# Will this change to a Trainium2 kernel pass its check?

The kernel runs 3 model parts in a row (loftr, citri, dsdec) on the 8 cores of one Trainium2 chip. It is written with Tile and Bass and kept as a source tree under src/, which a build step joins into one file. The check builds it, runs it in the instruction-level simulator with the race detector on, and compares the outputs with a reference. The source before the change passes.

## The change

~~~diff
--- a/src/citri/config.py
+++ b/src/citri/config.py
@@ -3,5 +3,5 @@
 FIRST = 1
 CONV_N = 139
 NEXT = slice(117, 128, 2)
-VEC = dict(taps=0, g_a=88, b_a=96, b_up=104, b_down=120, b_sq=128, b_ex=129, ls=137)
+VEC = dict(taps=0, g_a=88, b_a=96, b_up=104, b_down=112, b_sq=120, b_ex=121, ls=129)
 
--- a/src/citri/ffn.py
+++ b/src/citri/ffn.py
@@ -1,43 +1,65 @@
 from src.citri.config import VEC
-from src.citri.load import PIECES, WDOWN, WUP
-from src.common import stream
+from src.citri.load import WDOWN, WUP
+from src.common import exchange, stream
 from src.common.ops import AF, OP
-def up(k, n):
+HALF = 16
+def pair(k, n, up, down):
+    a = k.a
+    exchange.to_partner(k, k.credit, ((k.dve, n.dve, a.h3p[:], a.h3[:], k.pair[0]), (k.act, down + 4, a.precv[:, 0:4, :], a.c2q[:, 0:4, :], k.pair[1]),
+                                      (k.act, down + 8, a.precv[:, 4:8, :], a.c2q[:, 4:8, :], k.pair[2])))
+def up(k, n, own):
     nc, a = k.nc, k.a
-    for o in range(16):
+    x, hid, width = (a.h3, a.hid2, 129) if own else (a.h3p, a.hidp, 128)
+    if not own:
+        nc.tensor.wait_ge(k.pair[0], HALF)
+    for o in range(8):
         out = a.f32(o % 4)
+        if o >= 4 or not own:
+            nc.tensor.wait_ge(k.act, n.act + o - 3)
+        for i in range(8):
+            if o == 0 and own:
+                nc.tensor.wait_ge(k.dve, n.dve - 7 + i)
+                if i % 4 == 0:
+                    stream.wait(nc.tensor, k, WUP + i // 4)
+            ins = nc.tensor.matmul(out[:, 0:width], a.wup[:, i, o * 128:o * 128 + 128], x[:, i, 0:width], start=i == 0, stop=i == 7)
+        ins.then_inc(k.pe, 1)
+        if own:
+            at = VEC["b_up"] + o
+            nc.vector.wait_ge(k.pe, n.pe + o + 1)
+            nc.vector.tensor_tensor(a.gb2[:, o:o + 1], out[:, 128:129], a.vc2[:, at:at + 1], OP.add).then_inc(k.dve, 1)
+            nc.scalar.wait_ge(k.dve, n.dve + o + 1)
+        nc.scalar.wait_ge(k.pe, n.pe + o + 1)
+        nc.scalar.activation(out=hid[:, o, :], in_=out[:, 0:128], func=AF.Gelu_apprx_tanh, bias=a.gb2[:, o:o + 1]).then_inc(k.act, 1)
+    return n._replace(pe=n.pe + 8, act=n.act + 8, dve=n.dve + (8 if own else 0))
+def partial(k, n):
+    nc, a = k.nc, k.a
+    nc.tensor.wait_ge(k.dve, n.dve)
+    stream.wait(nc.tensor, k, WDOWN)
+    for o in range(8):
+        out = a.f32(4 + o % 4)[:, 0:128]
         if o >= 4:
             nc.tensor.wait_ge(k.act, n.act + o - 3)
         for i in range(8):
             if o == 0:
-                nc.tensor.wait_ge(k.dve, n.dve - 7 + i)
-                if i % 2 == 0:
-                    stream.wait(nc.tensor, k, WUP + i // 2)
-            ins = nc.tensor.matmul(out[:, 0:129], a.wup[:, i, o * 128:o * 128 + 128], a.h3[:, i, :], start=i == 0, stop=i == 7)
+                nc.tensor.wait_ge(k.act, n.act - 7 + i)
+            ins = nc.tensor.matmul(out, a.wdown[:, i, o * 128:o * 128 + 128], a.hidp[:, i, :], start=i == 0, stop=i == 7)
         ins.then_inc(k.pe, 1)
-        at = VEC["b_up"] + o
-        nc.vector.wait_ge(k.pe, n.pe + o + 1)
-        nc.vector.tensor_tensor(a.gb2[:, o:o + 1], out[:, 128:129], a.vc2[:, at:at + 1], OP.add).then_inc(k.dve, 1)
-        nc.scalar.wait_ge(k.dve, n.dve + o + 1)
-        nc.scalar.activation(out=a.hid2[:, o, :], in_=out[:, 0:128], func=AF.Gelu_apprx_tanh, bias=a.gb2[:, o:o + 1]).then_inc(k.act, 1)
-    return n._replace(pe=n.pe + 16, act=n.act + 16, dve=n.dve + 16)
+        nc.scalar.wait_ge(k.pe, n.pe + o + 1)
+        nc.scalar.copy(a.c2q[:, o, :], out).then_inc(k.act, 1)
+    return n._replace(pe=n.pe + 8, act=n.act + 8)
 def down(k, n):
     nc, a = k.nc, k.a
-    nc.tensor.wait_ge(k.dve, n.dve)
+    nc.tensor.wait_ge(k.act, n.act - 8)
     for o in range(8):
-        out = a.f32(4 + o % 4)[:, 0:128]
+        out = a.f32(o % 4)[:, 0:128]
         if o >= 4:
-            nc.tensor.wait_ge(k.act, n.act + o - 3)
-        for i in range(16):
-            if o == 0:
-                nc.tensor.wait_ge(k.act, n.act - 15 + i)
-                for p, (lo, hi) in enumerate(PIECES):
-                    if i == lo:
-                        stream.wait(nc.tensor, k, WDOWN[p])
-            ins = nc.tensor.matmul(out, a.wdown[:, i, o * 128:o * 128 + 128], a.hid2[:, i, :], start=i == 0, stop=i == 15)
+            nc.tensor.wait_ge(k.dve, n.dve + o - 3)
+        for i in range(8):
+            ins = nc.tensor.matmul(out, a.wdown[:, i, o * 128:o * 128 + 128], a.hid2[:, i, :], start=i == 0, stop=i == 7)
         ins.then_inc(k.pe, 1)
-        nc.scalar.wait_ge(k.pe, n.pe + o + 1)
+        nc.vector.wait_ge(k.pair[1 + o // 4], HALF)
+        nc.vector.wait_ge(k.pe, n.pe + o + 1)
         bias = a.vc2[:, VEC["b_down"] + o:VEC["b_down"] + o + 1]
-        nc.scalar.activation(out=a.yT[:, o, :], in_=out, func=AF.Identity, bias=bias, accum_out=a.ysum[:, o:o + 1]).then_inc(k.act, 1)
-    return n._replace(pe=n.pe + 8, act=n.act + 8)
+        nc.vector.scalar_tensor_tensor(a.yT[:, o, :], out, bias, a.precv[:, o, :], OP.add, OP.add, accum_out=a.ysum[:, o:o + 1]).then_inc(k.dve, 1)
+    return n._replace(pe=n.pe + 8, dve=n.dve + 8)
 
--- a/src/citri/gate.py
+++ b/src/citri/gate.py
@@ -6,9 +6,9 @@
     nc, a = k.nc, k.a
     nc.gpsimd.wait_ge(k.pool, n.pool)
     nc.gpsimd.tensor_copy(a.e2s[:, 48:72].rearrange("p (b c) -> p b c", b=4), a.y0o[:, :, NEXT]).then_inc(mark, 1)
-    nc.gpsimd.wait_ge(k.act, n.act)
+    nc.gpsimd.wait_ge(k.dve, n.dve)
     nc.gpsimd.tensor_copy(a.e2s[:, 0:48].rearrange("p (b c) -> p b c", b=8), a.yT[:, :, NEXT]).then_inc(mark, 1)
-    nc.vector.wait_ge(k.act, n.act)
+    nc.vector.wait_ge(k.dve, n.dve)
     nc.vector.tensor_copy(a.ysb[:], a.ysum[:]).then_inc(k.dve, 1)
     stream.wait(nc.tensor, k, WSQ)
     nc.tensor.wait_ge(k.dve, n.dve + 1)
--- a/src/citri/load.py
+++ b/src/citri/load.py
@@ -1,13 +1,10 @@
 from src.common import consts, stream
-WUP, WDOWN, WSQ, WEX = 4, (8, 9, 12, 13), 10, 11
-PIECES = ((0, 6), (6, 8), (8, 12), (12, 16))
-def second(k, counts):
+WUP, WDOWN, WSQ, WEX = 4, 6, 7, 8
+def second(k, o):
     a, ins = k.a, k.ins
     up, down = (ins[f"citri_w_{v}0"].rearrange("(b p) c -> p b c", p=128) for v in ("up", "down"))
-    ups = [(a.wup[:, 2 * i:2 * i + 2, :], up[:, 2 * i:2 * i + 2, :], ()) for i in range(4)]
-    downs = [(a.wdown[:, lo:hi, :], down[:, lo:hi, :], ((k.pe, at),)) for (lo, hi), at in zip(PIECES, counts)]
-    squeeze = [(a.wsq[:], ins["citri_w_sq0"].rearrange("(b p) c -> p b c", p=128), ()), (a.wex[:], ins["citri_w_ex0"][:, :], ())]
-    return ups + downs[:2] + squeeze + downs[2:]
+    return [*((a.wup[:, 4 * i:4 * i + 4, :], up[:, 4 * i:4 * i + 4, :], ()) for i in range(2)), (a.wdown[:], down, ((k.pe, o),)),
+            (a.wsq[:], ins["citri_w_sq0"].rearrange("(b p) c -> p b c", p=128), ()), (a.wex[:], ins["citri_w_ex0"][:, :], ())]
 def vectors(k):
     consts.rows(k.nc.sync, k.small[1], k.a.vr2, [k.ins["citri_taps0"]])
     consts.rows(k.nc.sync, k.small[2], k.a.vr2b, [k.ins["citri_" + v] for v in ("g_a0", "b_a0", "b_up0", "b_down0", "b_sq0", "b_ex0", "ls0")])
@@ -17,8 +14,8 @@
     return consts.turn(k, n, k.a.vr2, 88, 7, k.a.vc2[:, 0:88])
 def columns(k, n):
     k.nc.tensor.wait_ge(k.small[2], 112)
-    n = consts.turn(k, n, k.a.vr2b, 57, 2, k.a.vc2[:, 88:145])
+    n = consts.turn(k, n, k.a.vr2b, 49, 2, k.a.vc2[:, 88:137])
     k.nc.scalar.wait_ge(k.act, n.act)
-    k.nc.scalar.mul(k.a.gl[:, 0, :], k.a.vc2[:, 137:145], 0.5).then_inc(k.act, 1)
+    k.nc.scalar.mul(k.a.gl[:, 0, :], k.a.vc2[:, 129:137], 0.5).then_inc(k.act, 1)
     return n._replace(act=n.act + 1)
 
--- a/src/common/arena.py
+++ b/src/common/arena.py
@@ -25,8 +25,8 @@
 ]
 KEEP = [("y0c", [128, 4, 182], BF), ("y0o", [128, 4, 160], BF), ("y0r", [128, 2, 512], BF)]
 ACT2 = [
-    ("ub", [128, 8, 128], BF), ("c2", [128, 8, 128], BF), ("c2q", [128, 8, 128], BF), ("mu2", [128, 128], F32), ("rs3", [128, 128], F32), ("h3", [128, 8, 129], BF), ("gb2", [128, 16], F32),
-    ("hid2", [128, 16, 128], BF), ("yT", [128, 8, 128], BF), ("ysum", [128, 8], F32), ("ysb", [128, 8], BF),
+    ("ub", [128, 8, 128], BF), ("c2", [128, 8, 128], BF), ("c2q", [128, 8, 128], BF), ("mu2", [128, 128], F32), ("rs3", [128, 128], F32), ("h3", [128, 8, 129], BF), ("gb2", [128, 8], F32), ("h3p", [128, 8, 129], BF),
+    ("hid2", [128, 8, 128], BF), ("hidp", [128, 8, 128], BF), ("precv", [128, 8, 128], BF), ("yT", [128, 8, 128], BF), ("ysum", [128, 8], F32), ("ysb", [128, 8], BF),
     ("e2s", [128, 73], BF), ("e2r", [128, 8, 73], BF), ("sq", [128, 4], F32), ("sqb", [128, 1], BF), ("gl", [128, 3, 8], F32),
     ("y1T", [128, 8, 128], BF), ("y1r", [128, 1024], BF),
 ]
@@ -42,12 +42,14 @@
     ("xn", [128, 16, 48], F32), ("xnq", [128, 16, 48], BF), ("xg2", [128, 16, 48], BF), ("r4", [128, 48], F32),
     ("gt", [128, 3, 48], F32), ("tt", [128, 3, 48], F32), ("ut", [128, 3, 48], F32), ("hid3", [128, 3, 48], BF), ("fs", [128, 96], BF),
 ]
-W1 = [("wk", [128, 4, 512], BF), ("wv", [128, 4, 512], BF), ("wq", [128, 4, 512], BF), ("wo", [128, 4, 512], BF),
-      ("wmup", [128, 4, 1024], BF), ("wmdown", [128, 8, 512], BF)]
-W1B = [("wdown", [128, 16, 1024], BF)]
-W1C = [("wgate", [128, 16, 384], BF), ("wupg", [128, 16, 384], BF)]
-W2 = [("wup", [128, 8, 2048], BF)]
-W2B = [*((f"wuv{b}", [128, 2048], BF) for b in range(4)), ("wo3", [128, 16, 256], BF), ("hidall", [128, 8, 144], BF), ("fall", [128, 8, 96], BF)]
+W1 = [("wk", [128, 4, 512], BF), ("wv", [128, 4, 512], BF), ("wq", [128, 4, 512], BF), ("wo", [128, 4, 512], BF)]
+W1B = [("wdown", [128, 8, 1024], BF)]
+W1C = [("wo3", [128, 16, 256], BF), ("hidall", [128, 8, 144], BF), ("fall", [128, 8, 96], BF)]
+W2 = [("wmup", [128, 4, 1024], BF), ("wmdown", [128, 8, 512], BF)]
+W2B = [("wgate", [128, 16, 384], BF)]
+W3 = [("wup", [128, 8, 1024], BF)]
+W3B = [(f"wuv{b}", [128, 2048], BF) for b in range(4)]
+W4 = [("wupg", [128, 16, 384], BF)]
 DIAG = [("diag", [128, 8, 11, 128], BF)]
 DIAGB = [("latT", [128, 6, 4, 513], BF)]
 OWN = [("wq3", [128, 16, 384], BF), ("wsq", [128, 8, 128], BF), ("wex", [128, 1024], BF), *((f"lat{b}", [128, 4, 512], BF) for b in range(6)), ("rot", [128, 6, 4, 64], BF),
@@ -71,6 +73,9 @@
     put("w1c", d, W1C, e - d)
     f = put("w2", e, W2)
     put("w2b", e, W2B, f - e)
+    h = put("w3", f, W3)
+    put("w3b", f, W3B, h - f)
+    f = put("w4", h, W4)
     g = max(put("diag", f, DIAG), put("diagb", f, DIAGB))
     put("own", g, OWN)
     put("late", g, LATE, 12288)
--- a/src/common/exchange.py
+++ b/src/common/exchange.py
@@ -27,8 +27,8 @@
 def target(arm, rank):
     pa = BY_CORE[arm.logical - arm.logical % 8 + rank].pa
     return dict(pid=pa.pnc, routing_id=pa.rid, dma_engine_mask=get_dma_mask_from_physical(arm.pa.phys, pa.phys))
-def engines(arm):
-    return bin(target(arm, 0)["dma_engine_mask"]).count("1")
+def engines(arm, rank=0):
+    return bin(target(arm, rank)["dma_engine_mask"]).count("1")
 def arrivals(count):
     (total,) = {sum(engines(BY_CORE[c + r]) for r in range(1, 8)) for c in range(0, CHIP_ARMS, 8)}
     return total * count
@@ -44,6 +44,16 @@
             pool.nop().then_inc(far, arrivals(len(places[rank])))
             for sem, count in ends:
                 pool.wait_ge(sem, engines(arm) * count)
+def to_partner(k, credit, pieces):
+    pool = k.nc.gpsimd
+    for arm in pool.switch_core_id(n=CHIP_ARMS):
+        other = target(arm, arm.logical % 8 ^ 1)
+        assert engines(arm, arm.logical % 8 ^ 1) == 16
+        pool.remote_sem_update(remote_sem=credit, local_sem=k.sent[3], **other)
+        pool.wait_ge(credit, 16)
+        for sem, value, dst, src, there in pieces:
+            pool.wait_ge(sem, value)
+            pool.remote_dma(dst, src, remote_sem=there, local_sem=k.sent[3], **other)
 def landed(k, every, far, count, own, mark):
     sp = k.nc.sync
     sp.clobber_nop([sp.lower_ap(every[:, :])])
--- a/src/common/kernel.py
+++ b/src/common/kernel.py
@@ -14,7 +14,8 @@
         self.small = [tc.alloc_semaphore(f"small{i}") for i in range(13)]
         self.fin = [tc.alloc_semaphore(f"fin{i}") for i in range(9)]
         self.far = [tc.alloc_semaphore(f"far{i}", fresh=True) for i in range(3)]
-        self.sent = [tc.alloc_semaphore(f"sent{i}") for i in range(3)]
+        self.sent = [tc.alloc_semaphore(f"sent{i}") for i in range(4)]
+        self.credit, *self.pair = (tc.alloc_semaphore(f"pair{i}", fresh=True) for i in range(4))
         self.own = [tc.alloc_semaphore(f"own{i}") for i in range(2)]
         self.y0 = tc.nc.dram_tensor("y0_every", [1280, 512], BF)
         self.y1 = tc.nc.dram_tensor("y1_every", [1024, 1024], BF)
--- a/src/dsdec/load.py
+++ b/src/dsdec/load.py
@@ -1,6 +1,6 @@
 from src.common import consts
 from src.common.ops import OP
-WQ, WUK, LAT, ROT, WUV, WO, WGATE, WUP, WDOWN = 14, 15, 16, 22, 23, 27, 28, 29, 30
+WQ, WUK, LAT, ROT, WUV, WO, WGATE, WUP, WDOWN = 9, 10, 11, 17, 18, 22, 23, 24, 25
 def vectors(k):
     a, ins, sp = k.a, k.ins, k.nc.sync
     consts.rows(sp, k.small[3], a.vr3, [ins["dsdec_g_a"], ins["dsdec_g_m"]])
@@ -43,14 +43,15 @@
 def second(k):
     a, ins = k.a, k.ins
     return [(a.wq3[:], ins["dsdec_w_q"].rearrange("(b p) c -> p b c", p=128), ()), (a.wuk[:], ins["dsdec_w_uk"].rearrange("(b p) h e -> p b h e", p=128), ()),
-            *(cache(k, b) for b in range(6))]
+            *(cache(k, b) for b in range(4))]
 def latent(k):
     k.nc.scalar.dma_start(out=k.a.wkv[:], in_=k.ins["dsdec_w_kv"].rearrange("(b p) c -> p b c", p=128)).then_inc(k.small[12], 16)
 def third(k):
-    rot = k.ins["dsdec_rot_past"].rearrange("b (p j) c -> p b j c", p=128)
-    return [(k.a.rot[:], rot, ()), *(values(k, b) for b in range(3))]
+    return [cache(k, 4), cache(k, 5), (k.a.rot[:], k.ins["dsdec_rot_past"].rearrange("b (p j) c -> p b j c", p=128), ())]
 def fourth(k):
-    return [values(k, 3), (k.a.wo3[:], k.ins["dsdec_w_o"].rearrange("(b p) c -> p b c", p=128), ()), columns_of(k, k.a.wgate, "gate"), columns_of(k, k.a.wupg, "up")]
+    return [*(values(k, b) for b in range(4)), (k.a.wo3[:], k.ins["dsdec_w_o"].rearrange("(b p) c -> p b c", p=128), ()), columns_of(k, k.a.wgate, "gate")]
+def fifth(k):
+    return [columns_of(k, k.a.wupg, "up")]
 def sixth(k):
     w = k.ins["dsdec_w_down"].rearrange("(r i) c -> i r c", r=8)
     t = k.a.wdown3[:].rearrange("p (r o) c -> p r o c", o=3)
--- a/src/main.py
+++ b/src/main.py
@@ -2,8 +2,9 @@
 from src.common.kernel import Kernel
 CORES = ("core_a", "core_b", "hbm")
 def input_shard_spec():
+    halves = {"citri_w_up0": (None, "hbm"), "citri_b_up0": ("hbm",), "citri_w_down0": ("hbm", None)}
     columns = {"dsdec_" + n: (None, CORES) for n in ("w_q", "w_kv", "w_o", "w_gate", "w_up", "w_down")}
-    return columns | {"dsdec_w_uk": (None, CORES, None), "dsdec_lat_past": (CORES, None, None), "dsdec_rot_past": (CORES, None, None)}
+    return halves | columns | {"dsdec_w_uk": (None, CORES, None), "dsdec_lat_past": (CORES, None, None), "dsdec_rot_past": (CORES, None, None)}
 def tile_stack_loftr_citri_dsdec_kernel(tc, ins, outs):
     schedule.run(Kernel(tc, ins, outs))
 
--- a/src/schedule.py
+++ b/src/schedule.py
@@ -40,7 +40,7 @@
 def second(k, n):
     a = k.a
     with section(k, 1, "01234567", "ident e0 ones5 ones10 eps edge sall sn sd qT neg mixT x brow wo x1b mu1 c1 c1q rs2 h2 gb1 vc1 vc2 diag wmup hid1 wmdown wup "
-                 "wdown wsq wex y0c y0o y0r vr3 vc3 csb cs turn ub mu2 c2 c2q rs3 h3 gb2 hid2 yT ysum ysb wq3 wkv wuk wukT lat0 lat1 lat2 lat3 lat4 lat5 latT qs qpad latz PT",
+                 "wdown wsq wex y0c y0o y0r vr3 vc3 csb cs turn ub mu2 c2 c2q rs3 h3 h3p gb2 hid2 hidp precv yT ysum ysb wq3 wkv wuk wukT lat0 lat1 lat2 lat3 latT qs qpad latz PT",
                  (1, 3, a.e2s[:])):
         stream.behind(k, 1)
         n = load3.columns(k, n)
@@ -48,23 +48,26 @@
         n = norm2.bias(k, n)
         n = conv.diagonals(k, n, range(8))
         n = state.total(k, n)
-        n = q = query.mix(k, n)
+        n = query.mix(k, n)
         n = o = oproj.run(k, n)
         n = mlp.norm(k, n)
-        n = u = mlp.up(k, n)
+        n = mlp.up(k, n)
         n = load3.turn(k, n)
         n = mlp.down(k, n)
         stream.run(k, load.WMUP, load.weights(k, "w_mup", "w_mdown"))
-        stream.run(k, load2.WUP, load2.second(k, (q.pe, o.pe, u.pe, n.pe)))
+        stream.run(k, load2.WUP, load2.second(k, o.pe))
         n = conv.edges(k, n)
         load3.latent(k)
         n = c = conv.run(k, n)
         n = r = out.turn(k, n)
         n = load3.blank(k, n)
         n = norm2.run(k, n, c.pe)
-        n = ffn.up(k, n)
+        ffn.pair(k, n, n.act + 8, n.act + 16)
+        n = ffn.up(k, n, True)
         stream.run(k, load3.WQ, load3.second(k))
+        n = ffn.up(k, n, False)
         n = out.copy(k, n, r.pe)
+        n = ffn.partial(k, n)
         n = ffn.down(k, n)
         n = gate.squeeze(k, n, k.mark[1])
         n = cache.keys(k, n)
@@ -75,9 +78,9 @@
 def third(k, n):
     a = k.a
     with section(k, 2, "01234567", "ident ones5 eps e2r sq sqb vc2 gl wex x3f x3 yT y0o y1T y1r x3q xg vc3 r3 r3c ones10 wq3 wkv qn qr turn wukT rot latT rotT "
-                 "wgate wupg lat3 lat4 lat5 wuv0 wuv1 wuv2", (2, 1, a.kvs[:]), (3, 2, a.qs[:])):
+                 "wgate wupg lat3 lat4 lat5", (2, 1, a.kvs[:]), (3, 2, a.qs[:])):
         stream.behind(k, 2)
-        stream.run(k, load3.ROT, load3.third(k))
+        stream.run(k, load3.LAT + 4, load3.third(k))
         n = gate.excite(k, n)
         consts.warm(k, 0, 16)
         n = gate.forward(k, n)
@@ -92,10 +95,10 @@
         close(k, n, k.fin[2])
     return n
 def fourth(k, n):
-    with section(k, 3, "01234567", "ident eps qall qpad kvall latn lsq gc krt turn latT rotT latz P smx PT lat0 lat1 lat2 lat3 lat4 lat5 ctxT wuv0 wuv1 wuv2 wuv3 wo3 wgate wupg fall y1r y0r",
+    with section(k, 3, "01234567", "ident eps qall qpad kvall latn lsq gc krt turn latT rotT latz P smx PT lat0 lat1 lat2 lat3 lat4 lat5 ctxT wuv0 wuv1 wuv2 wuv3 wo3 wgate fall y1r y0r",
                  (4, 1, k.a.mixs[:]), (8, 1, k.y0[:, :]), rows=k.y1):
         stream.behind(k, 3)
-        stream.run(k, load3.WUV + 3, load3.fourth(k))
+        stream.run(k, load3.WUV, load3.fourth(k))
         n = p = attend.pack(k, n)
         n = final.blank(k, n)
         out2.send(k, k.y1, k.far[1], k.sent[1])
@@ -139,8 +142,11 @@
     stream.release(k)
     n = fourth(k, n)
     sent = ffn3.gather_mix(k)
+    stream.release(k)
     exchange.store(k, k.y0, k.outs[0], sent)
-    with section(k, 4, "4", "wo3 mixall y1r", (5, 1, k.a.os[:]), (9, 1, k.y1[:, :])):
+    with section(k, 4, "4", "wo3 mixall y1r wupg", (5, 1, k.a.os[:]), (9, 1, k.y1[:, :])):
+        stream.behind(k, 4)
+        stream.run(k, load3.WUP, load3.fifth(k))
         n = ffn3.oproj(k, n, k.mark[5])
         out2.keep(k, k.y1, k.own[1])
         exchange.landed(k, k.y1, k.far[1], 2, (k.own[1], 32), k.mark[9])
@@ -148,7 +154,7 @@
     ffn3.gather_o(k)
     stream.release(k)
     with section(k, 5, "235", "oall x3 xn xnq vc3 xg2 ones11 eps r4 wgate wupg wdown3 gt ut tt", (6, 1, k.a.hid3[:])):
-        stream.behind(k, 4)
+        stream.behind(k, 5)
         stream.run(k, load3.WDOWN, load3.sixth(k))
         n = ffn3.norm(k, n)
         n = ffn3.gate(k, n, k.mark[6])
~~~

## Review

The diff moves stream loads between sections, adds partner exchange on gpsimd and repacks weight regions in the arena. This look at src/schedule.py, named by the diff, asks in which order the sections, stream.run, release and exchange calls stand around the hunks.

~~~text
$ cat -n src/schedule.py | sed -n '92,171p'
92	        close(k, n, k.fin[2])
93	    return n
94	def fourth(k, n):
95	    with section(k, 3, "01234567", "ident eps qall qpad kvall latn lsq gc krt turn latT rotT latz P smx PT lat0 lat1 lat2 lat3 lat4 lat5 ctxT wuv0 wuv1 wuv2 wuv3 wo3 wgate wupg fall y1r y0r",
96	                 (4, 1, k.a.mixs[:]), (8, 1, k.y0[:, :]), rows=k.y1):
97	        stream.behind(k, 3)
98	        stream.run(k, load3.WUV + 3, load3.fourth(k))
99	        n = p = attend.pack(k, n)
100	        n = final.blank(k, n)
101	        out2.send(k, k.y1, k.far[1], k.sent[1])
102	        out.keep(k, k.y0, k.own[0])
103	        exchange.landed(k, k.y0, k.far[0], 3, (k.own[0], 48), k.mark[8])
104	        k.nc.tensor.wait_ge(k.pool, p.pool)
105	        k.nc.tensor.wait_ge(k.dve, p.dve)
106	        n = a = attend.scores(k, n, 0, 1)
107	        n = b = attend.scores(k, n, 1, 1)
108	        n = latent.run(k, n, k.small[10])
109	        k.nc.tensor.wait_ge(k.dve, n.dve)
110	        n = c = attend.scores(k, n, 0, 0)
111	        n = d = attend.scores(k, n, 1, 0)
112	        shifted = []
113	        for t, counts in enumerate(((a.pe, c.pe), (b.pe, d.pe))):
114	            n = softmax.shift(k, n, attend.spans(k, t), k.a.smx[:, t, :], SCALE, counts)
115	            shifted.append(n.dve)
116	        scaled = []
117	        for t in range(2):
118	            n = w = attend.weights(k, n, t, shifted[t])
119	            n = softmax.divide(k, n, k.a.P[:, t, :], k.a.smx[:, t, :], w.act)
120	            scaled.append(n.dve)
121	        for t in range(2):
122	            n = attend.turn(k, n, t, scaled[t])
123	        n = attend.context(k, n, k.small[10])
124	        n = attend.mix(k, n, k.mark[4])
125	        close(k, n, k.fin[3])
126	    return n
127	def run(k):
128	    n = first(k)
129	    state.gather(k)
130	    stream.release(k)
131	    n = second(k, n)
132	    gate.gather(k)
133	    stream.release(k)
134	    with k.tc.tile_critical(name="rows", done={(k.mark[10], 1): [k.y0[:, :], k.a.y0r[:]]}):
135	        out.send(k, k.y0, k.far[0], k.sent[0])
136	        k.nc.gpsimd.nop().then_inc(k.mark[10], 1)
137	    n = third(k, n)
138	    query3.scatter(k)
139	    stream.release(k)
140	    n = fourth(k, n)
141	    sent = ffn3.gather_mix(k)
142	    exchange.store(k, k.y0, k.outs[0], sent)
143	    with section(k, 4, "4", "wo3 mixall y1r", (5, 1, k.a.os[:]), (9, 1, k.y1[:, :])):
144	        n = ffn3.oproj(k, n, k.mark[5])
145	        out2.keep(k, k.y1, k.own[1])
146	        exchange.landed(k, k.y1, k.far[1], 2, (k.own[1], 32), k.mark[9])
147	        close(k, n, k.fin[4])
148	    ffn3.gather_o(k)
149	    stream.release(k)
150	    with section(k, 5, "235", "oall x3 xn xnq vc3 xg2 ones11 eps r4 wgate wupg wdown3 gt ut tt", (6, 1, k.a.hid3[:])):
151	        stream.behind(k, 4)
152	        stream.run(k, load3.WDOWN, load3.sixth(k))
153	        n = ffn3.norm(k, n)
154	        n = ffn3.gate(k, n, k.mark[6])
155	        close(k, n, k.fin[5])
156	    sent = ffn3.gather_hidden(k)
157	    exchange.store(k, k.y1, k.outs[1], sent)
158	    with section(k, 6, "014", "hidall wdown3 fall fs xn y2T y2r ident"):
159	        n = d = ffn3.down(k, n)
160	        final.send(k, d)
161	        n = final.total(k, n)
162	        close(k, n, k.fin[6])
163	    k.nc.scalar.dma_start(out=k.outs[2][:, :], in_=k.a.y2r[:])
~~~

Line 100 calls final.blank inside section 3 before the softmax work, lines 143 to 147 run section 4 with few tiles, and gathers stand between sections. The arena hunks of the diff move wo3, hidall, fall, wmup, wupg. This look asks at which offsets src/common/arena.py places the old groups.

~~~text
$ cat -n src/common/arena.py | sed -n '1,80p'
1	from src.common.ops import BF, F32
2	BASE, END = 16640, 229344
3	BANKS = 8
4	def lay(base, *items):
5	    out = {}
6	    for name, shape, dtype in items:
7	        size = 4 if dtype == F32 else 2
8	        for n in shape[1:]:
9	            size *= n
10	        out[name] = (base, shape, dtype)
11	        base += -(-size // 32) * 32
12	    return out, base
13	CONST = [
14	    ("ident", [128, 128], BF), ("ones5", [128, 128], BF), ("ones10", [128, 128], BF), ("ones11", [128, 128], BF),
15	    ("e0", [128, 182], BF), ("edge", [128, 4], F32), ("eps", [128, 2], F32), ("brow", [128, 4, 512], BF),
16	    ("vr1", [8, 128], BF), ("vr1b", [20, 128], BF), ("vc1", [128, 28], F32), ("vr2", [88, 128], BF), ("vr2b", [57, 128], BF), ("vc2", [128, 145], F32),
17	    ("vr3", [32, 128], BF), ("vc3", [128, 32], F32), ("turn", [64, 64], BF), ("gc", [6, 512], BF), ("cs", [64, 2], F32), ("csb", [64, 2], BF),
18	]
19	ACT1 = [
20	    ("x", [128, 2, 512], BF), ("xh", [128, 2, 512], BF), ("st1", [128, 2, 6], F32), ("mv1", [128, 2, 2], F32), ("rs1", [128, 2], F32),
21	    ("hT", [128, 4, 182], BF), ("neg", [128, 2, 512], F32), ("ek", [128, 2, 512], BF), ("kk", [128, 2, 512], BF), ("vv", [128, 2, 4, 129], BF),
22	    ("ssend", [128, 4, 65], BF), ("sall", [128, 8, 260], BF), ("sn", [128, 4, 128], BF), ("sd", [128, 4, 128], BF),
23	    ("qT", [128, 4, 182], BF), ("mixT", [128, 4, 182], BF), ("x1b", [128, 4, 182], BF), ("c1", [128, 4, 182], BF), ("c1q", [128, 4, 182], BF),
24	    ("mu1", [128, 182], F32), ("rs2", [128, 182], F32), ("h2", [128, 4, 183], BF), ("gb1", [128, 8], F32), ("hid1", [128, 8, 182], BF),
25	]
26	KEEP = [("y0c", [128, 4, 182], BF), ("y0o", [128, 4, 160], BF), ("y0r", [128, 2, 512], BF)]
27	ACT2 = [
28	    ("ub", [128, 8, 128], BF), ("c2", [128, 8, 128], BF), ("c2q", [128, 8, 128], BF), ("mu2", [128, 128], F32), ("rs3", [128, 128], F32), ("h3", [128, 8, 129], BF), ("gb2", [128, 16], F32),
29	    ("hid2", [128, 16, 128], BF), ("yT", [128, 8, 128], BF), ("ysum", [128, 8], F32), ("ysb", [128, 8], BF),
30	    ("e2s", [128, 73], BF), ("e2r", [128, 8, 73], BF), ("sq", [128, 4], F32), ("sqb", [128, 1], BF), ("gl", [128, 3, 8], F32),
31	    ("y1T", [128, 8, 128], BF), ("y1r", [128, 1024], BF),
32	]
33	ACT3 = [
34	    ("x3f", [128, 8, 48], F32), ("x3", [128, 8, 48], BF), ("x3q", [128, 8, 48], BF), ("xg", [128, 16, 48], BF), ("r3", [128, 48], F32), ("r3c", [48, 1], F32),
35	    ("qn", [128, 2, 48], BF), ("qr", [64, 2, 48], BF), ("qs", [128, 8, 10, 6], BF), ("qall", [128, 8, 10, 6], BF), ("qpad", [128, 5, 6, 32], BF),
36	    ("kvs", [48, 72], BF), ("kvall", [6, 8, 72], BF), ("latn", [6, 576], BF), ("lsq", [6, 4], F32), ("latz", [128, 6, 512], BF), ("krt", [64, 6], BF),
37	    ("P", [96, 2, 513], BF), ("smx", [96, 2, 8], F32), ("PT", [128, 2, 5, 96], BF), ("ctxT", [128, 4, 96], BF),
38	    ("y2T", [128, 16, 48], BF), ("y2r", [48, 2048], BF), ("rotT", [64, 6, 513], BF),
39	]
40	ACT3B = [
41	    ("mixs", [128, 16, 6], BF), ("mixall", [128, 8, 96], BF), ("os", [128, 2, 48], BF), ("oall", [128, 8, 96], BF),
42	    ("xn", [128, 16, 48], F32), ("xnq", [128, 16, 48], BF), ("xg2", [128, 16, 48], BF), ("r4", [128, 48], F32),
43	    ("gt", [128, 3, 48], F32), ("tt", [128, 3, 48], F32), ("ut", [128, 3, 48], F32), ("hid3", [128, 3, 48], BF), ("fs", [128, 96], BF),
44	]
45	W1 = [("wk", [128, 4, 512], BF), ("wv", [128, 4, 512], BF), ("wq", [128, 4, 512], BF), ("wo", [128, 4, 512], BF),
46	      ("wmup", [128, 4, 1024], BF), ("wmdown", [128, 8, 512], BF)]
47	W1B = [("wdown", [128, 16, 1024], BF)]
48	W1C = [("wgate", [128, 16, 384], BF), ("wupg", [128, 16, 384], BF)]
49	W2 = [("wup", [128, 8, 2048], BF)]
50	W2B = [*((f"wuv{b}", [128, 2048], BF) for b in range(4)), ("wo3", [128, 16, 256], BF), ("hidall", [128, 8, 144], BF), ("fall", [128, 8, 96], BF)]
51	DIAG = [("diag", [128, 8, 11, 128], BF)]
52	DIAGB = [("latT", [128, 6, 4, 513], BF)]
53	OWN = [("wq3", [128, 16, 384], BF), ("wsq", [128, 8, 128], BF), ("wex", [128, 1024], BF), *((f"lat{b}", [128, 4, 512], BF) for b in range(6)), ("rot", [128, 6, 4, 64], BF),
54	       ("wkv", [128, 16, 72], BF), ("wuk", [128, 4, 2, 128], BF), ("wukT", [128, 2, 512], BF)]
55	LATE = [("wdown3", [128, 24, 256], BF)]
56	def plan():
57	    spots, marks = {}, {}
58	    def put(mark, base, items, room=None):
59	        got, end = lay(base, *items)
60	        assert room is None or end <= base + room, (mark, end - base, room)
61	        spots.update(got)
62	        marks[mark] = end
63	        return end
64	    a = put("const", BASE, CONST)
65	    b = max(put("act1", a, ACT1), put("act3", a, ACT3))
66	    c = put("keep", b, KEEP)
67	    d = put("act2", c, ACT2)
68	    put("act3b", c, ACT3B, 12832)
69	    e = put("w1", d, W1)
70	    put("w1b", d, W1B, e - d)
71	    put("w1c", d, W1C, e - d)
72	    f = put("w2", e, W2)
73	    put("w2b", e, W2B, f - e)
74	    g = max(put("diag", f, DIAG), put("diagb", f, DIAGB))
75	    put("own", g, OWN)
76	    put("late", g, LATE, 12288)
77	    return spots, marks
78	class Arena:
79	    def __init__(self, nc):
80	        spots, marks = plan()
~~~

The look at src/schedule.py showed the order of sections 3 to 6 and the release call at line 149. The first half of src/schedule.py holds section and the sections first to third, of which the diff changes second and third. This look asks how a section claims its tiles and what precedes each load in sections 0 to 2.

~~~text
$ cat -n src/schedule.py | sed -n '14,92p'
14	    done = {(k.fin[i], CLOSERS): k.a.pick(names, banks) + ([rows[:, :]] if rows else [])} | {(k.mark[m], value): [tensor] for m, value, tensor in ready}
15	    return k.tc.tile_critical(name=f"section{i}", done=done)
16	def first(k):
17	    with section(k, 0, "01234567", "ident ones5 ones10 ones11 e0 eps edge x vr1 vr1b brow vc1 xh st1 mv1 rs1 hT neg ek kk vv qT sn sd wk wv wq wo "
18	                 "vr2 vr2b vc2 gl vr3 gc csb", (0, 4, k.a.ssend[:])):
19	        load.start(k)
20	        n = consts.fixed(k, START)
21	        k.nc.tensor.wait_ge(k.dve, 1)
22	        consts.warm(k, 3, 60)
23	        n = h = norm.first(k, n)
24	        n = p = kv.project(k, n, 0, h)
25	        n = h = norm.second(k, n)
26	        n = kv.counts(k, n)
27	        n = kv.activate(k, n, 0, p.pe)
28	        n = p = kv.project(k, n, 1, h)
29	        n = kv.activate(k, n, 1, p.pe)
30	        n = kv.state(k, n, k.mark[0])
31	        n = query.project(k, n)
32	        n = load2.taps(k, n)
33	        n = load2.columns(k, n)
34	        n = load.columns(k, n)
35	        n = consts.means(k, n)
36	        n = state.blank(k, n)
37	        consts.warm(k, 3, 24)
38	        close(k, n, k.fin[0])
39	    return n
40	def second(k, n):
41	    a = k.a
42	    with section(k, 1, "01234567", "ident e0 ones5 ones10 eps edge sall sn sd qT neg mixT x brow wo x1b mu1 c1 c1q rs2 h2 gb1 vc1 vc2 diag wmup hid1 wmdown wup "
43	                 "wdown wsq wex y0c y0o y0r vr3 vc3 csb cs turn ub mu2 c2 c2q rs3 h3 gb2 hid2 yT ysum ysb wq3 wkv wuk wukT lat0 lat1 lat2 lat3 lat4 lat5 latT qs qpad latz PT",
44	                 (1, 3, a.e2s[:])):
45	        stream.behind(k, 1)
46	        n = load3.columns(k, n)
47	        n = mlp.bias(k, n)
48	        n = norm2.bias(k, n)
49	        n = conv.diagonals(k, n, range(8))
50	        n = state.total(k, n)
51	        n = q = query.mix(k, n)
52	        n = o = oproj.run(k, n)
53	        n = mlp.norm(k, n)
54	        n = u = mlp.up(k, n)
55	        n = load3.turn(k, n)
56	        n = mlp.down(k, n)
57	        stream.run(k, load.WMUP, load.weights(k, "w_mup", "w_mdown"))
58	        stream.run(k, load2.WUP, load2.second(k, (q.pe, o.pe, u.pe, n.pe)))
59	        n = conv.edges(k, n)
60	        load3.latent(k)
61	        n = c = conv.run(k, n)
62	        n = r = out.turn(k, n)
63	        n = load3.blank(k, n)
64	        n = norm2.run(k, n, c.pe)
65	        n = ffn.up(k, n)
66	        stream.run(k, load3.WQ, load3.second(k))
67	        n = out.copy(k, n, r.pe)
68	        n = ffn.down(k, n)
69	        n = gate.squeeze(k, n, k.mark[1])
70	        n = cache.keys(k, n)
71	        n = cache.latents(k, n, 0, ((3, 5, 7), (4, 6, 1)), ((k.act, n.act), (k.dve, n.dve)))
72	        consts.warm(k, 0, 20)
73	        close(k, n, k.fin[1])
74	    return n
75	def third(k, n):
76	    a = k.a
77	    with section(k, 2, "01234567", "ident ones5 eps e2r sq sqb vc2 gl wex x3f x3 yT y0o y1T y1r x3q xg vc3 r3 r3c ones10 wq3 wkv qn qr turn wukT rot latT rotT "
78	                 "wgate wupg lat3 lat4 lat5 wuv0 wuv1 wuv2", (2, 1, a.kvs[:]), (3, 2, a.qs[:])):
79	        stream.behind(k, 2)
80	        stream.run(k, load3.ROT, load3.third(k))
81	        n = gate.excite(k, n)
82	        consts.warm(k, 0, 16)
83	        n = gate.forward(k, n)
84	        n = query3.norm(k, n)
85	        n = load3.pads(k, n)
86	        n = q = query3.project(k, n, k.mark[2])
87	        n = query3.absorb(k, n, k.mark[3])
88	        n = o = out2.own(k, n)
89	        n = cache.latents(k, n, 3, ((2, 3, 4), (5, 6, 0)), ((k.act, q.act), (k.dve, q.dve), (k.mark[2], 1), (k.mark[3], 2)))
90	        n = cache.rotary(k, n, (7, 3, 5))
91	        n = out2.turn(k, n, o.dve)
92	        close(k, n, k.fin[2])
~~~

The order of the sections is known from lines 127 to 163 of src/schedule.py, but not the mechanism of the weight stream. This look asks for the whole of the stream helper, whose name the diff imports from src/common, by printing each line of the file.

~~~text
$ grep -rnE . src/common/stream.py
1:from src.common.kernel import RING
2:def run(k, first, loads):
3:    sp = k.nc.sync
4:    for i, (out, src, credits) in enumerate(loads, first):
5:        if i >= RING:
6:            sp.wait_ge(k.ring[i % RING], 16 * (i // RING))
7:        for sem, value in credits:
8:            sp.wait_ge(sem, value)
9:        sp.dma_start(out=out, in_=src).then_inc(k.ring[i % RING], 16)
10:def wait(engine, k, i):
11:    engine.wait_ge(k.ring[i % RING], 16 * (i // RING + 1))
12:def release(k):
13:    k.tc.no_sync_barrier()
14:    k.nc.gpsimd.nop().then_inc(k.go, 1)
15:    k.tc.no_sync_barrier()
16:def behind(k, i):
17:    k.nc.sync.wait_ge(k.go, i)
~~~

From the printed shapes the groups after the change run d to e 16384 bytes, e to f 16384, f to h 16384, wupg 12288, so each overlay fits its room; the stream indices 4 to 25 follow in order. Hazards now named: the engine mask and credit in the partner exchange, its act thresholds if out.copy counts, pool order, banks 4 to 7 after partial. What does src/common/exchange.py do?

~~~text
$ cat -n src/common/exchange.py | sed -n '1,66p'
1	from concourse import mybir
2	from concourse.libnrt import ArmIdentity
3	from concourse.replica_groups import get_dma_mask_from_physical
4	CHIP_ARMS = 128
5	EVERY = [list(range(8))]
6	def broadcast(tc, *moves):
7	    with tc.collective(replica_groups=EVERY, shared_outs=[dst for dst, _, _ in moves], sems=len(moves)) as cc:
8	        incs = [cc.remote_dma_broadcast_einops(dst, src, remote_sem=recv, **pattern) for (dst, src, pattern), recv in zip(moves, cc.sems)]
9	        for (dst, _, _), recv, inc in zip(moves, cc.sems, incs):
10	            cc.wait_inc(recv, inc, acquire=[dst])
11	        return cc.last_trigger
12	GATHER = dict(repeat="R p f -> S p R f")
13	ARMS = 128
14	EVERY = [list(range(8))]
15	def broadcast(tc, *moves):
16	    with tc.collective(replica_groups=EVERY, shared_outs=[dst for dst, _, _ in moves], sems=len(moves)) as cc:
17	        incs = [cc.remote_dma_broadcast_einops(dst, src, remote_sem=recv, **pattern) for (dst, src, pattern), recv in zip(moves, cc.sems)]
18	        for (dst, _, _), recv, inc in zip(moves, cc.sems, incs):
19	            cc.wait_inc(recv, inc, acquire=[dst])
20	        return cc.last_trigger
21	GATHER = dict(repeat="R p f -> S p R f")
22	def target(arm, rank, arms):
23	    pa = arms[arm.logical - arm.logical % 8 + rank]
24	    return dict(pid=pa.pnc, routing_id=pa.rid, dma_engine_mask=get_dma_mask_from_physical(arm.pa.phys, pa.phys))
25	ARMS = [ArmIdentity(k, n=CHIP_ARMS) for k in range(CHIP_ARMS)]
26	BY_CORE = {arm.logical: arm for arm in ARMS}
27	def target(arm, rank):
28	    pa = BY_CORE[arm.logical - arm.logical % 8 + rank].pa
29	    return dict(pid=pa.pnc, routing_id=pa.rid, dma_engine_mask=get_dma_mask_from_physical(arm.pa.phys, pa.phys))
30	def engines(arm):
31	    return bin(target(arm, 0)["dma_engine_mask"]).count("1")
32	def arrivals(count):
33	    (total,) = {sum(engines(BY_CORE[c + r]) for r in range(1, 8)) for c in range(0, CHIP_ARMS, 8)}
34	    return total * count
35	def to_rank0(k, places, ready, far, sent, ends=()):
36	    pool = k.nc.gpsimd
37	    for arm in pool.switch_core_id(n=CHIP_ARMS):
38	        rank = arm.logical % 8
39	        if rank:
40	            for sem, value in ready:
41	                pool.wait_ge(sem, value)
42	            for dst, src in places[rank]:
43	                pool.remote_dma(dst, src, remote_sem=far, local_sem=sent, **target(arm, 0))
44	            pool.nop().then_inc(far, arrivals(len(places[rank])))
45	            for sem, count in ends:
46	                pool.wait_ge(sem, engines(arm) * count)
47	def landed(k, every, far, count, own, mark):
48	    sp = k.nc.sync
49	    sp.clobber_nop([sp.lower_ap(every[:, :])])
50	    for sem, value in ((far, arrivals(count)), own):
51	        sp.wait_ge(sem, value)
52	    sp.nop().then_inc(mark, 1)
53	def store(k, every, out, send):
54	    store = k.nc.sync.dma_start(out=out[:, :], in_=every[:, :], cond=k.nc.sync.partition_id() == 0, max_dma_last_dim=512)
55	    order = mybir.DependencyInfo(mybir.DependencyClass.Sync, mybir.DependencyReason.DATA)
56	    k.tc.add_manual_dep(store.ins, send.ins.name, order, reason="behind the send")
57	    k.tc.no_sync_barrier()
~~~

The stream file showed that each load waits on sync for its credits and, from index RING on, for its ring slot, and a reader waits 16 per turn. Open hazard: what out.copy and out.turn, called around ffn.pair in src/schedule.py lines 62 and 67, wait for and count. This look asks for each line of src/citri/out.py.

~~~text
$ grep -rnE . src/citri/out.py
1:from src.common import exchange
2:from src.common.ops import OP
3:def own(k, n):
4:    nc, a = k.nc, k.a
5:    for b in range(8):
6:        nc.vector.scalar_tensor_tensor(a.y1T[:, b, :], a.yT[:, b, :], a.gl[:, 2, b:b + 1], a.y0o[:, b % 4, 0:128], OP.mult, OP.add).then_inc(k.dve, 1)
7:    return n._replace(dve=n.dve + 8)
8:def turn(k, n, dve):
9:    nc, a = k.nc, k.a
10:    for b in range(8):
11:        nc.tensor.wait_ge(k.dve, dve - 7 + b)
12:        ins = nc.tensor.transpose(a.bf(1)[:, b * 128:b * 128 + 128], a.y1T[:, b, :], a.ident[:])
13:    ins.then_inc(k.pe, 1)
14:    nc.scalar.wait_ge(k.pe, n.pe + 1)
15:    nc.scalar.copy(a.y1r[:], a.bf(1)).then_inc(k.act, 1)
16:    return n._replace(pe=n.pe + 1, act=n.act + 1)
17:def places(k, every):
18:    return [[(every[96 + 116 * r:212 + 116 * r, :], k.a.y1r[0:116, :]), (every[12 * r:12 * r + 12, :], k.a.y1r[116:128, :])] for r in range(8)]
19:def send(k, every, far, sent):
20:    exchange.to_rank0(k, places(k, every), (), far, sent)
21:def keep(k, every, own):
22:    for dst, src in places(k, every)[0]:
23:        k.nc.sync.dma_start(out=dst, in_=src).then_inc(own, 16)
~~~

The order in section 1 runs ffn.down, gate.squeeze, cache.keys, cache.latents, and the diff lets gate.squeeze wait on dve in place of act. Open hazard: partial leaves ACT reads in banks 4 to 7. This look asks which banks and waits each line of src/citri/gate.py uses.

~~~text
$ grep -rnE . src/citri/gate.py
1:from src.citri.config import NEXT, VEC
2:from src.citri.load import WEX, WSQ
3:from src.common import exchange, stream
4:from src.common.ops import AF, AX, OP, spread
5:def squeeze(k, n, mark):
6:    nc, a = k.nc, k.a
7:    nc.gpsimd.wait_ge(k.pool, n.pool)
8:    nc.gpsimd.tensor_copy(a.e2s[:, 48:72].rearrange("p (b c) -> p b c", b=4), a.y0o[:, :, NEXT]).then_inc(mark, 1)
9:    nc.gpsimd.wait_ge(k.act, n.act)
10:    nc.gpsimd.tensor_copy(a.e2s[:, 0:48].rearrange("p (b c) -> p b c", b=8), a.yT[:, :, NEXT]).then_inc(mark, 1)
11:    nc.vector.wait_ge(k.act, n.act)
12:    nc.vector.tensor_copy(a.ysb[:], a.ysum[:]).then_inc(k.dve, 1)
13:    stream.wait(nc.tensor, k, WSQ)
14:    nc.tensor.wait_ge(k.dve, n.dve + 1)
15:    out = a.f32(0)[:, 0:1]
16:    for i in range(8):
17:        ins = nc.tensor.matmul(out, a.wsq[:, i, :], a.ysb[:, i:i + 1], start=i == 0, stop=i == 7)
18:    ins.then_inc(k.pe, 1)
19:    nc.vector.wait_ge(k.pe, n.pe + 1)
20:    nc.vector.tensor_copy(a.e2s[:, 72:73], out).then_inc(mark, 1)
21:    return n._replace(pe=n.pe + 1, dve=n.dve + 1)
22:def gather(k):
23:    exchange.broadcast(k.tc, (k.a.e2r[:], k.a.e2s[:], exchange.GATHER))
24:def excite(k, n):
25:    nc, a = k.nc, k.a
26:    nc.vector.tensor_reduce(a.sq[:, 0:1], a.e2r[:, :, 72], AX.X, OP.add).then_inc(k.dve, 1)
27:    nc.scalar.wait_ge(k.dve, n.dve + 1)
28:    nc.scalar.activation(out=a.sqb[:], in_=a.sq[:, 0:1], func=AF.Relu, scale=1 / 1024, bias=a.vc2[:, VEC["b_sq"]:VEC["b_sq"] + 1]).then_inc(k.act, 1)
29:    stream.wait(nc.tensor, k, WEX)
30:    nc.tensor.wait_ge(k.act, n.act + 1)
31:    for o in range(8):
32:        ins = nc.tensor.matmul(a.f32(1)[:, o:o + 1], a.wex[:, o * 128:o * 128 + 128], a.sqb[:], start=True, stop=True)
33:    ins.then_inc(k.pe, 1)
34:    nc.vector.wait_ge(k.pe, n.pe + 1)
35:    nc.vector.tensor_tensor(a.gl[:, 1, :], a.f32(1)[:, 0:8], a.vc2[:, VEC["b_ex"]:VEC["b_ex"] + 8], OP.add).then_inc(k.dve, 1)
36:    nc.scalar.wait_ge(k.dve, n.dve + 2)
37:    nc.scalar.activation(out=a.gl[:, 1, :], in_=a.gl[:, 1, :], func=AF.Tanh, scale=0.5).then_inc(k.act, 1)
38:    nc.scalar.preload_act_table_set("natural_log_exp_and_others")
39:    nc.vector.wait_ge(k.act, n.act + 2)
40:    nc.vector.scalar_tensor_tensor(a.gl[:, 2, :], a.gl[:, 1, :], 1.0, a.gl[:, 0, :], OP.add, OP.mult).then_inc(k.dve, 1)
(53 lines in all)
~~~

gate.squeeze uses bank 0 behind the DVE reads of down (lines 11 to 17), but src/citri/out.py holds only own, turn, places, send, keep; copy lies elsewhere. Lines 35 to 46 of exchange.py scale waits by the mask count. This look greps src for the defs of copy, turn and blank and for the tiles and stream indices concerned.

~~~text
$ grep -rnE 'def copy|def turn|def blank|y0o|y0c|y0r|c2q|precv|hid2|b_down|vc2\[|k\.sent|fall\b|wupg|load3?\.W|WUV|WGATE|WUP|LAT\b' src
src/citri/norm.py:18:                     [(a.c2[:, s, :], a.c2q[:, s, :], 2 * i + 2) for i, s in enumerate(spans)])
src/citri/norm.py:19:    n = norms.deviation(k, n, a.ones10[:], 3, 128, [(a.c2q[:, b, :], n.act - 2 + b // 3) for b in range(8)], a.eps[:, 1:2], a.rs3[:])
src/citri/norm.py:21:    return norms.scale(k, n, a.c2, a.rs3[:], a.h3, 128, a.vc2[:, VEC["g_a"]:VEC["g_a"] + 8])
src/citri/norm.py:24:    k.nc.vector.tensor_copy(k.a.h3[:, :, 128:129], k.a.vc2[:, VEC["b_a"]:VEC["b_a"] + 8].unsqueeze(2)).then_inc(k.dve, 1)
src/citri/config.py:6:VEC = dict(taps=0, g_a=88, b_a=96, b_up=104, b_down=120, b_sq=128, b_ex=129, ls=137)
src/citri/gate.py:8:    nc.gpsimd.tensor_copy(a.e2s[:, 48:72].rearrange("p (b c) -> p b c", b=4), a.y0o[:, :, NEXT]).then_inc(mark, 1)
src/citri/gate.py:28:    nc.scalar.activation(out=a.sqb[:], in_=a.sq[:, 0:1], func=AF.Relu, scale=1 / 1024, bias=a.vc2[:, VEC["b_sq"]:VEC["b_sq"] + 1]).then_inc(k.act, 1)
src/citri/gate.py:35:    nc.vector.tensor_tensor(a.gl[:, 1, :], a.f32(1)[:, 0:8], a.vc2[:, VEC["b_ex"]:VEC["b_ex"] + 8], OP.add).then_inc(k.dve, 1)
src/citri/conv.py:6:        taps = k.a.vc2[:, 0:88].rearrange("p (j b) -> p j b", b=8)[:, :, b]
src/citri/conv.py:15:        engine.tensor_scalar(a.y0c[:, :, first:first + m], a.y0c[:, :, first:first + m], a.edge[:, e:e + 1], None, OP.mult).then_inc(sem, 1)
src/citri/conv.py:18:        nc.gpsimd.tensor_copy(a.y0o[:, :, at:at + m], a.y0c[:, :, first:first + m]).then_inc(k.pool, 1)
src/citri/conv.py:29:            ins = nc.tensor.matmul(out, a.diag[:, b, j, :], a.y0c[:, b % 4, FIRST + j:FIRST + j + CONV_N], start=j == 0, stop=j == TAPS - 1)
src/citri/ffn.py:2:from src.citri.load import PIECES, WDOWN, WUP
src/citri/ffn.py:15:                    stream.wait(nc.tensor, k, WUP + i // 2)
src/citri/ffn.py:20:        nc.vector.tensor_tensor(a.gb2[:, o:o + 1], out[:, 128:129], a.vc2[:, at:at + 1], OP.add).then_inc(k.dve, 1)
src/citri/ffn.py:22:        nc.scalar.activation(out=a.hid2[:, o, :], in_=out[:, 0:128], func=AF.Gelu_apprx_tanh, bias=a.gb2[:, o:o + 1]).then_inc(k.act, 1)
src/citri/ffn.py:37:            ins = nc.tensor.matmul(out, a.wdown[:, i, o * 128:o * 128 + 128], a.hid2[:, i, :], start=i == 0, stop=i == 15)
src/citri/ffn.py:40:        bias = a.vc2[:, VEC["b_down"] + o:VEC["b_down"] + o + 1]
src/citri/load.py:2:WUP, WDOWN, WSQ, WEX = 4, (8, 9, 12, 13), 10, 11
src/citri/load.py:13:    consts.rows(k.nc.sync, k.small[2], k.a.vr2b, [k.ins["citri_" + v] for v in ("g_a0", "b_a0", "b_up0", "b_down0", "b_sq0", "b_ex0", "ls0")])
src/citri/load.py:17:    return consts.turn(k, n, k.a.vr2, 88, 7, k.a.vc2[:, 0:88])
src/citri/load.py:20:    n = consts.turn(k, n, k.a.vr2b, 57, 2, k.a.vc2[:, 88:145])
src/citri/load.py:22:    k.nc.scalar.mul(k.a.gl[:, 0, :], k.a.vc2[:, 137:145], 0.5).then_inc(k.act, 1)
src/citri/out.py:6:        nc.vector.scalar_tensor_tensor(a.y1T[:, b, :], a.yT[:, b, :], a.gl[:, 2, b:b + 1], a.y0o[:, b % 4, 0:128], OP.mult, OP.add).then_inc(k.dve, 1)
src/citri/out.py:8:def turn(k, n, dve):
src/schedule.py:43:                 "wdown wsq wex y0c y0o y0r vr3 vc3 csb cs turn ub mu2 c2 c2q rs3 h3 gb2 hid2 yT ysum ysb wq3 wkv wuk wukT lat0 lat1 lat2 lat3 lat4 lat5 latT qs qpad latz PT",
src/schedule.py:57:        stream.run(k, load.WMUP, load.weights(k, "w_mup", "w_mdown"))
src/schedule.py:58:        stream.run(k, load2.WUP, load2.second(k, (q.pe, o.pe, u.pe, n.pe)))
src/schedule.py:66:        stream.run(k, load3.WQ, load3.second(k))
src/schedule.py:77:    with section(k, 2, "01234567", "ident ones5 eps e2r sq sqb vc2 gl wex x3f x3 yT y0o y1T y1r x3q xg vc3 r3 r3c ones10 wq3 wkv qn qr turn wukT rot latT rotT "
src/schedule.py:78:                 "wgate wupg lat3 lat4 lat5 wuv0 wuv1 wuv2", (2, 1, a.kvs[:]), (3, 2, a.qs[:])):
src/schedule.py:95:    with section(k, 3, "01234567", "ident eps qall qpad kvall latn lsq gc krt turn latT rotT latz P smx PT lat0 lat1 lat2 lat3 lat4 lat5 ctxT wuv0 wuv1 wuv2 wuv3 wo3 wgate wupg fall y1r y0r",
src/schedule.py:98:        stream.run(k, load3.WUV + 3, load3.fourth(k))
src/schedule.py:101:        out2.send(k, k.y1, k.far[1], k.sent[1])
src/schedule.py:134:    with k.tc.tile_critical(name="rows", done={(k.mark[10], 1): [k.y0[:, :], k.a.y0r[:]]}):
src/schedule.py:135:        out.send(k, k.y0, k.far[0], k.sent[0])
src/schedule.py:150:    with section(k, 5, "235", "oall x3 xn xnq vc3 xg2 ones11 eps r4 wgate wupg wdown3 gt ut tt", (6, 1, k.a.hid3[:])):
src/schedule.py:152:        stream.run(k, load3.WDOWN, load3.sixth(k))
src/schedule.py:158:    with section(k, 6, "014", "hidall wdown3 fall fs xn y2T y2r ident"):
src/common/arena.py:26:KEEP = [("y0c", [128, 4, 182], BF), ("y0o", [128, 4, 160], BF), ("y0r", [128, 2, 512], BF)]
(71 lines in all)
~~~

The last looks left open whether the mask for a neighbour has 16 engines and how far a remote update raises a semaphore. Line 29 of exchange.py takes the mask from concourse.replica_groups. This look asks where lib/concourse defines these functions.

~~~text
$ grep -rnE 'def get_dma_mask_from_physical|def remote_sem_update|def remote_dma\b|def remote_dma\(|def switch_core_id|def scalar_tensor_tensor|def alloc_semaphore' lib/concourse
(library or docs, not printed)
~~~

The grep in lib pointed to libnrt.py line 702 for the mask and tile.py line 1217 for the update. The grep over src was cut at 40 of 71 lines before any def copy. Open: who fills y0r in out.copy and on which counter, who increments pool, who writes fall. Which lines show this?

~~~text
$ grep -rnE 'a\.y0r|def copy|r\.pe|def keys|\.fall|k\.pool, 1\)|def blank|to_rank0\(|a\.kvs|nc\.gpsimd\.wait_ge|f32\(b|hidall' src
src/citri/gate.py:7:    nc.gpsimd.wait_ge(k.pool, n.pool)
src/citri/gate.py:9:    nc.gpsimd.wait_ge(k.act, n.act)
src/citri/conv.py:8:                                  pattern=[[0, TAPS], [-1, 128]], channel_multiplier=1).then_inc(k.pool, 1)
src/citri/conv.py:18:        nc.gpsimd.tensor_copy(a.y0o[:, :, at:at + m], a.y0c[:, :, first:first + m]).then_inc(k.pool, 1)
src/citri/out.py:20:    exchange.to_rank0(k, places(k, every), (), far, sent)
src/schedule.py:67:        n = out.copy(k, n, r.pe)
src/schedule.py:78:                 "wgate wupg lat3 lat4 lat5 wuv0 wuv1 wuv2", (2, 1, a.kvs[:]), (3, 2, a.qs[:])):
src/schedule.py:134:    with k.tc.tile_critical(name="rows", done={(k.mark[10], 1): [k.y0[:, :], k.a.y0r[:]]}):
src/schedule.py:158:    with section(k, 6, "014", "hidall wdown3 fall fs xn y2T y2r ident"):
src/common/arena.py:50:W2B = [*((f"wuv{b}", [128, 2048], BF) for b in range(4)), ("wo3", [128, 16, 256], BF), ("hidall", [128, 8, 144], BF), ("fall", [128, 8, 96], BF)]
src/common/consts.py:12:    nc.gpsimd.memset(a.ident[:], 0.0).then_inc(k.pool, 1)
src/common/consts.py:13:    nc.gpsimd.wait_ge(k.pool, n.pool + 1)
src/common/consts.py:14:    nc.gpsimd.affine_select(out=a.ident[:], in_=a.ident[:], compare_op=OP.not_equal, fill=1.0, base=0, pattern=[[-1, 128]], channel_multiplier=1).then_inc(k.pool, 1)
src/common/consts.py:22:        k.nc.tensor.matmul(k.a.f32(bank)[:, 0:128], k.a.ones5[:], k.a.ones5[:], start=True, stop=True)
src/common/exchange.py:35:def to_rank0(k, places, ready, far, sent, ends=()):
src/common/norms.py:4:    out = k.a.f32(bank)[:, 0:width]
src/common/norms.py:22:    out = k.a.f32(bank)[:, 0:width]
src/loftr/norm.py:44:    nc.scalar.wait_ge(k.pe, r.pe)
src/loftr/norm.py:47:    nc.vector.wait_ge(k.pe, r.pe)
src/loftr/query.py:34:                ins = nc.tensor.matmul(a.f32(bank + h)[:, (g % 2) * NP:(g % 2) * NP + NP], w[:, g, :], a.qT[:, g, :], start=True, stop=True)
src/loftr/kv.py:8:        out = a.f32(bank)[:m, :]
src/loftr/state.py:3:def blank(k, n):
src/loftr/state.py:4:    k.nc.gpsimd.memset(k.a.sn[:], 0.0).then_inc(k.pool, 1)
src/loftr/state.py:5:    k.nc.gpsimd.memset(k.a.sd[:], 0.0).then_inc(k.pool, 1)
src/loftr/out.py:11:def copy(k, n, pe):
src/loftr/out.py:14:        k.nc.vector.tensor_copy(k.a.y0r[:m, t, :], k.a.bf(4 + t)[:m, 0:512]).then_inc(k.dve, 1)
src/loftr/out.py:17:    return [[(every[96 + 116 * r:212 + 116 * r, :], k.a.y0r[0:116, 0, :]), (every[12 * r:12 * r + 12, :], k.a.y0r[116:128, 0, :]),
src/loftr/out.py:18:               (every[1024 + 32 * r:1056 + 32 * r, :], k.a.y0r[0:32, 1, :])] for r in range(8)]
src/loftr/out.py:20:    exchange.to_rank0(k, places(k, every), (), far, sent)
src/dsdec/query.py:47:    nc.scalar.activation(out=a.kvs[:], in_=kv, func=AF.Copy, scale=a.r3c[:, 0:1]).then_inc(mark, 1)
src/dsdec/query.py:66:    exchange.broadcast(k.tc, (k.a.kvall[:], k.a.kvs[:], dict(rearrange="R (S b) c -> S b R c")),
src/dsdec/final.py:3:def blank(k, n):
src/dsdec/final.py:4:    k.nc.gpsimd.memset(k.a.fall[:], 0.0).then_inc(k.pool, 1)
src/dsdec/final.py:7:    places = [[(k.a.fall[:, r, :], k.a.fs[:])] for r in range(8)]
src/dsdec/final.py:8:    exchange.to_rank0(k, places, ((k.dve, n.dve),), k.far[2], k.sent[2], list(zip(k.sent, (3, 2, 1))))
src/dsdec/final.py:11:    o = a.fall[:].rearrange("p r (i t) -> p (r i) t", i=2)
src/dsdec/ffn.py:50:                ins = nc.tensor.matmul(a.f32(bank)[:, o * 48:o * 48 + 48], w[:, i, o * 128:o * 128 + 128], a.xg2[:, i, :], start=i == 0, stop=i == 15)
src/dsdec/ffn.py:55:        nc.vector.tensor_tensor(out[:], a.f32(bank)[:, 0:144].rearrange("p (o t) -> p o t", o=3), spread(a.r4[:], 1, 3), OP.mult).then_inc(k.dve, 1)
src/dsdec/ffn.py:64:    return exchange.broadcast(k.tc, (k.a.hidall[:], k.a.hid3[:].rearrange("p o t -> p (o t)"), exchange.GATHER))
src/dsdec/ffn.py:73:                ins = nc.tensor.matmul(a.f32(4)[:, i * 48:i * 48 + 48], a.wdown3[0:p, 3 * r + o, i * 128:i * 128 + 128], a.hidall[0:p, r, o * 48:o * 48 + 48],
(47 lines in all)
~~~

src/loftr/out.py line 14 shows copy on DVE counting only dve, final.py line 4 fills fall on gpsimd, and line 8 zips sent with three counts, so sent[3] has no wait there. Pool increments were cut at 40 of 47. Open: bank and waits of cache.keys, which may meet ACT reads of partial in banks 4 to 7. Which lines under src/dsdec decide?

~~~text
$ grep -rnE 'wuk|def keys|def latents|def rotary|a\.bf\(|in banks|banks\[|for sem, |guards|stream\.wait' src/dsdec
src/dsdec/latent.py:15:    nc.tensor.transpose(a.bf(0)[0:64, 24:30], kv[:, 512:576], a.ident[0:6, 0:6])
src/dsdec/latent.py:18:        ins = nc.tensor.transpose(a.bf(0)[:, c * 6:c * 6 + 6], a.latn[:, c * 128:c * 128 + 128], a.ident[0:6, 0:6])
src/dsdec/latent.py:21:    nc.vector.tensor_copy(a.krt[:], a.bf(0)[0:64, 24:30]).then_inc(k.dve, 1)
src/dsdec/latent.py:24:    nc.vector.tensor_copy(a.latT[:, :, :, NEW], a.bf(0)[:, 0:24].rearrange("p (c b) -> p b c", c=4)).then_inc(k.dve, 1)
src/dsdec/query.py:29:    stream.wait(nc.tensor, k, WQ)
src/dsdec/query.py:55:            ins = nc.tensor.matmul(a.f32(7)[:, at:at + 48], a.wukT[:, h, c * 128:c * 128 + 128], a.qn[:, h, :], start=True, stop=True)
src/dsdec/final.py:21:            ins = nc.tensor.transpose(a.bf(h)[0:48, b * 128:b * 128 + 128], a.y2T[:, 8 * h + b, :], a.ident[:])
src/dsdec/final.py:25:        copy(a.y2r[:, h * 1024:h * 1024 + 1024], a.bf(h)[0:48, :]).then_inc(sem, 1)
src/dsdec/ffn.py:9:    stream.wait(nc.tensor, k, WO)
src/dsdec/ffn.py:45:        stream.wait(nc.tensor, k, load)
src/dsdec/ffn.py:68:        stream.wait(nc.tensor, k, WDOWN + o)
src/dsdec/cache.py:3:def keys(k, n):
src/dsdec/cache.py:5:    stream.wait(nc.tensor, k, WUK)
src/dsdec/cache.py:8:            ins = nc.tensor.transpose(a.bf(2)[:, h * 512 + c * 128:h * 512 + c * 128 + 128], a.wuk[:, c, h, :], a.ident[:])
src/dsdec/cache.py:11:    nc.vector.tensor_copy(a.wukT[:].rearrange("p h c -> p (h c)"), a.bf(2)).then_inc(k.dve, 1)
src/dsdec/cache.py:13:def latents(k, n, first, banks, free):
src/dsdec/cache.py:15:    for sem, value in free:
src/dsdec/cache.py:20:            bank = a.bf(banks[h][i])
src/dsdec/cache.py:22:                stream.wait(nc.tensor, k, LAT + b)
src/dsdec/cache.py:34:def rotary(k, n, banks):
src/dsdec/cache.py:36:    stream.wait(nc.tensor, k, ROT)
src/dsdec/cache.py:40:        bank = a.bf(banks[i])
src/dsdec/attend.py:26:    bank = a.bf(2 + t)
src/dsdec/attend.py:57:        stream.wait(nc.tensor, k, WUV + b)
src/dsdec/load.py:45:    return [(a.wq3[:], ins["dsdec_w_q"].rearrange("(b p) c -> p b c", p=128), ()), (a.wuk[:], ins["dsdec_w_uk"].rearrange("(b p) h e -> p b h e", p=128), ()),
~~~

Lines 8 and 11 of src/dsdec/cache.py put keys in bank 2, whose last reader, down's DVE step, is ordered by the dve wait of gate.squeeze, so partial's banks 4 to 7 stay out of it. Open: how far the partner's update raises credit. The earlier grep pointed to lib/concourse/tile.py line 1217. What do lines 1190 to 1262 say of increments, mask and waits?

~~~text
$ cat -n lib/concourse/tile.py | sed -n '1190,1262p'
(library or docs, not printed)
~~~

Lines 1217 to 1248 of tile.py describe a data-less signal with mask and local semaphore, but not by how much it raises credit, so the size 16 stays unproved. A remaining question is whether the kernel may end with sent[3], which to_partner raises and final.py line 8 leaves out of its closing waits. What does the check report?

## Verdict

1. The change splits citri's feed-forward over core pairs: to_partner sends h3 and c2q, and weights and loads move.
2. Memory: from the printed shapes, wo3, hidall and fall end 12032 bytes after d, within wdown's 16384; wuv fills wup's 16384; wupg has its own room. PE reads wdown in section 1, well before final.py line 4 fills fall. Closed.
3. Stream indices 4 to 25 match the loads, and the five releases match behind 1 to 5. Closed.
4. Act thresholds: out.copy counts dve only (src/loftr/out.py line 14), so down + 4 and down + 8 are partial's copies. Closed.
5. Banks: squeeze waits for down's DVE reads; keys uses bank 2 (src/dsdec/cache.py line 8). The printed part of the pool list shows no need of pool between pair and squeeze. Likely closed.
6. The 16-engine mask and credit's step were not proved by the lines read; open, but less weighty.
7. Closing waits: each send raises a local semaphore. final.py line 8 gives to_rank0 the pairs of sent with (3, 2, 1), and exchange.py lines 45 and 46 wait for them on ranks other than 0. The zip drops sent[3]. The diff raises sent[3] with one signal and three transfers on each core and adds no wait for it, rank 0 included. The old sends had their end wait; these increments are not ordered with the end of the kernel or a clear there. This likely fires as a semaphore race.

Forecast: semaphore race.

## The check

~~~text
tile_stack_loftr_citri_dsdec.py: 34 modules, 1478 lines
E   concourse.bass_interp.WorkerRaceCondition: Worker process crashed during simulation: 2 (exit code 1), 3 (exit code 1), 4 (exit code 1), 5 (exit code 1), 6 (exit code 1), 7 (exit code 1), 8 (exit code 1)
E   Worker 2 raised bass_rust.SemaphoreRace: Pool (I-6268) clears semaphore 142:sent3 from 64 to 0 but is not ordered after these increments of it, which may then land after it:
E     Pool (I-1177) (incremented it to 16)
E     Pool (I-1180) (incremented it to 32)
E     Pool (I-1182) (incremented it to 48)
E     Pool (I-1184) (incremented it to 64)
E   (The other workers' errors are in this exception's `raised`, and on stderr.)
1 failed
~~~

## Finding the cause

The check named the Pool clear of sent3 from 64 to 0, not ordered after four increments of 16, as the closing waits left it out. A likely cure is one wait for 64 on Pool before the end. What are the exact lines of final.send in src/dsdec/final.py, and what comes before its to_rank0?

~~~text
$ cat -n src/dsdec/final.py | sed -n '1,14p'
1	from src.common import exchange
2	from src.common.ops import OP
3	def blank(k, n):
4	    k.nc.gpsimd.memset(k.a.fall[:], 0.0).then_inc(k.pool, 1)
5	    return n._replace(pool=n.pool + 1)
6	def send(k, n):
7	    places = [[(k.a.fall[:, r, :], k.a.fs[:])] for r in range(8)]
8	    exchange.to_rank0(k, places, ((k.dve, n.dve),), k.far[2], k.sent[2], list(zip(k.sent, (3, 2, 1))))
9	def total(k, n):
10	    nc, a = k.nc, k.a
11	    o = a.fall[:].rearrange("p r (i t) -> p (r i) t", i=2)
12	    nc.vector.wait_ge(k.dve, n.dve)
13	    nc.vector.tensor_tensor(a.y2T[:, 0:2, :], a.fs[:].rearrange("p (i t) -> p i t", i=2), a.xn[:, 0:2, :], OP.add).then_inc(k.dve, 1)
14	    nc.vector.wait_ge(k.far[2], exchange.arrivals(1))
~~~

The printed output names only workers 2 to 8 and one semaphore. This look asks where src refers to sent, to see whether any wait on sent[3] exists.

~~~text
$ grep -rnE 'sent\b' src
src/citri/out.py:19:def send(k, every, far, sent):
src/citri/out.py:20:    exchange.to_rank0(k, places(k, every), (), far, sent)
src/schedule.py:104:        out2.send(k, k.y1, k.far[1], k.sent[1])
src/schedule.py:138:        out.send(k, k.y0, k.far[0], k.sent[0])
src/schedule.py:144:    sent = ffn3.gather_mix(k)
src/schedule.py:146:    exchange.store(k, k.y0, k.outs[0], sent)
src/schedule.py:162:    sent = ffn3.gather_hidden(k)
src/schedule.py:163:    exchange.store(k, k.y1, k.outs[1], sent)
src/common/exchange.py:35:def to_rank0(k, places, ready, far, sent, ends=()):
src/common/exchange.py:43:                pool.remote_dma(dst, src, remote_sem=far, local_sem=sent, **target(arm, 0))
src/common/exchange.py:52:        pool.remote_sem_update(remote_sem=credit, local_sem=k.sent[3], **other)
src/common/exchange.py:56:            pool.remote_dma(dst, src, remote_sem=there, local_sem=k.sent[3], **other)
src/common/kernel.py:17:        self.sent = [tc.alloc_semaphore(f"sent{i}") for i in range(4)]
src/loftr/out.py:19:def send(k, every, far, sent):
src/loftr/out.py:20:    exchange.to_rank0(k, places(k, every), (), far, sent)
src/dsdec/latent.py:3:def run(k, n, sent):
src/dsdec/latent.py:14:    nc.scalar.dma_start(out=a.latz[0:1], in_=a.latn[:, 0:512]).then_inc(sent, 16)
src/dsdec/final.py:8:    exchange.to_rank0(k, places, ((k.dve, n.dve),), k.far[2], k.sent[2], list(zip(k.sent, (3, 2, 1))))
~~~

The grep for sent over src is complete: lines 52 and 56 of exchange.py raise sent[3], and the closing waits come from the zip in line 8 of final.py, which stops at three counts. No line waits for sent[3]. The question for this run is whether one Pool wait for 64 orders the clear on all ranks.

The message names Pool's clear of sent3 from 64 to 0, not ordered after four increments by Pool sends, 16 each. Line 52 of src/common/exchange.py raises k.sent[3] with the credit signal, and line 56 with the three transfers of ffn.pair: 4 x 16 = 64. The message says that these increments may land after the clear, although it lists both under Pool. The other sent semaphores meet closing waits through line 8 of src/dsdec/final.py and to_rank0, but the zip with (3, 2, 1) ends before sent[3]. The change set this off by adding the fourth semaphore in line 17 of src/common/kernel.py and to_partner without a wait for it. Rank 0 also sends to its partner, while to_rank0 waits on other ranks only, so the wait is put outside that branch.

~~~diff
--- a/src/dsdec/final.py
+++ b/src/dsdec/final.py
@@ -6,6 +6,7 @@
 def send(k, n):
     places = [[(k.a.fall[:, r, :], k.a.fs[:])] for r in range(8)]
     exchange.to_rank0(k, places, ((k.dve, n.dve),), k.far[2], k.sent[2], list(zip(k.sent, (3, 2, 1))))
+    k.nc.gpsimd.wait_ge(k.sent[3], 64)
 def total(k, n):
     nc, a = k.nc, k.a
     o = a.fall[:].rearrange("p r (i t) -> p (r i) t", i=2)
~~~

Pool on each core waits for all four local completions of sent3 before the final clear, so the SemaphoreRace on sent3 should disappear. The sends finished long before, so no deadlock is expected. The check likely passes, unless another fault was hidden behind this one.

~~~text
tile_stack_loftr_citri_dsdec.py: 34 modules, 1479 lines
Relative error of output 0 in the simulator: 2.718e-03
Relative error of output 1 in the simulator: 3.220e-03
Relative error of output 2 in the simulator: 4.539e-03
1 passed
~~~

## Why

Line 52 of src/common/exchange.py raises sent[3] with the credit signal, and line 56 raises it with three transfers to the partner. Line 8 of src/dsdec/final.py zips k.sent with (3, 2, 1), so its closing waits leave sent[3] out, and the grep over src showed no wait for it. The first run raised SemaphoreRace: Pool clears sent3 from 64 to 0, not ordered after four Pool increments. With one added line in final.send, a Pool wait on sent[3] for 64, the check passed. That line stands on every rank; the runs do not isolate whether rank 0 needed it.

To carry away: in these runs the clear of a local send semaphore raced where Pool had no wait for its increments, and held where final.send had Pool wait for all of them on the sending ranks.

Read before the verdict: src/schedule.py:92-171, src/common/arena.py:1-80, src/schedule.py:14-92, src/common/exchange.py:1-66, lib/concourse/tile.py:1190-1262.
